# Will this change to a Trainium2 kernel pass its check?

The kernel runs 3 model parts in a row (ast, sdxl, stablelm) on the 8 cores of one Trainium2 chip. It is written with Tile and Bass and kept as a source tree under src/, which a build step joins into one file. The check builds it, runs it in the instruction-level simulator with the race detector on, and compares the outputs with a reference. The source before the change passes.

## The change

~~~diff
--- a/src/common/spreadffn.py
+++ b/src/common/spreadffn.py
@@ -64,7 +64,7 @@
     def total(b):
         n0, n1 = blocks[b]
         if b == len(blocks) - 1:
-            keep_warm(env, 10)
+            keep_warm(env, 4)
         ps = mem.bank([TOK, n1 - n0], F32)
         nc.tensor.matmul(ps[:], lhsT=env.ones[:, :TOK], rhs=row[:, n0:n1], start=True, stop=False)
         for r in range(CORES):
@@ -73,5 +73,5 @@
         stats.add(out[:, n0:n1])
         if extra:
             extra(b)
-    pipeline([(product, 0), (total, 1)], len(blocks))
+    pipeline([(product, 0), (total, 2)], len(blocks))
 
--- a/src/schedule.py
+++ b/src/schedule.py
@@ -24,7 +24,7 @@
     vectors = ast_layer.Vectors(env, first, rest)
     sdxl, lm = sdxl_layer.Layer(env, others), stablelm_layer.Layer(env, others)
     asts = [ast_layer.Layer(env, i, vectors) for i in range(2)]
-    env.stream.between = {1: first, 6: rest} | {8 + i: group for i, group in enumerate(others.split(2))}
+    env.stream.between = {1: first, 6: rest} | {11 + i: group for i, group in enumerate(others.split(2))}
     lm.folded.clear()
     x, stats = asts[0].attention(x, stats)
     mem.scope = "ast0"
~~~

## Review

The change lowers keep_warm from 10 to 4, delays total by one more step in the spread feed-forward pipeline, and moves the stream.between keys from 8 to 11. What do the product and total stages in src/common/spreadffn.py allocate and read?

~~~text
$ cat -n src/common/spreadffn.py | sed -n '1,78p'
1	from src.common.env import ACT, ALU, BF16, CORES, F32, P, TOK
2	from src.common.order import pipeline
3	from src.common.section import Section
4	from src.common.warm import keep_warm
5	HALF = TOK // 2
6	THIRDS = HALF // 16
7	TILES = CORES * TOK // P
8	DEPTH = 4
9	def share(env, hT, kt, places, busy):
10	    halves = []
11	    for a in range(2):
12	        half = env.net.region(places[a], CORES * kt * HALF).rearrange("p (r f) -> p r f", r=CORES)
13	        arrival = env.net.gather(half, hT[:, a].rearrange("p k t -> p (k t)"), "R p f -> S p R f")
14	        halves.append(half.rearrange("p r (k i t) -> p k i r t", k=kt, t=16))
15	    keep_warm(env, busy)
16	    return halves, arrival
17	def hidden(env, halves, places, kt, tiles, weights, cols, keys):
18	    nc, mem = env.nc, env.mem
19	    hid = mem.tile("hid", [P, tiles, TOK // 16, CORES, 16], BF16)
20	    banks = [[mem.bank([P, THIRDS, CORES * 16], F32) for _ in weights] for _ in range(DEPTH)]
21	    gelus = [mem.tile("gelu", [P, THIRDS, CORES * 16], F32) for _ in range(3)]
22	    biases = [cols[key] for key in keys]
23	    with Section(env, "hidden", ("pe", "act", "dve")) as s:
24	        for n, (a, m) in enumerate((a, m) for a in range(2) for m in range(tiles)):
25	            if n >= DEPTH:
26	                s.dve.wait(nc.tensor, n - DEPTH + 1)
27	            for w, ps in zip(weights, banks[n % DEPTH]):
28	                for k in range(kt):
29	                    last = nc.tensor.matmul(ps[:], lhsT=w.at(k, m * P, (m + 1) * P), rhs=halves[a][:, k], start=k == 0, stop=k == kt - 1)
30	                s.pe.did(last)
31	            (gate, up), gelu = banks[n % DEPTH], gelus[n % 3]
32	            s.pe.wait(nc.scalar, 2 * n + 1)
33	            if n >= 3:
34	                s.dve.wait(nc.scalar, n - 2)
35	            s.act.did(nc.scalar.activation(gelu[:], gate[:], ACT.Gelu_apprx_tanh, bias=biases[0][:, m : m + 1]))
36	            s.pe.wait(nc.vector, 2 * n + 2)
37	            s.act.wait(nc.vector, n + 1)
38	            out = hid[:, m, THIRDS * a : THIRDS * (a + 1)].rearrange("p i s t -> p i (s t)")
39	            s.dve.did(nc.vector.scalar_tensor_tensor(out, up[:], biases[1][:, m : m + 1], gelu[:], op0=ALU.add, op1=ALU.mult))
40	        s.pe.release(*(env.net.tiles[place] for place in places), *(slot for w in weights for _, _, slot in w.pieces))
41	        s.dve.release(hid, cols.tile, *(ps for pair in banks for ps in pair), *gelus)
42	    return hid
43	def down(env, x, row, hid, w, blocks, places, out, stats, extra=None, aside=None):
44	    nc, mem, tiles, got = env.nc, env.mem, hid.shape[1], {}
45	    def product(b):
46	        n0, n1 = blocks[b]
47	        part, banks = mem.tile("part", [P, TILES, n1 - n0], BF16), [mem.bank([P, n1 - n0], F32) for _ in range(TILES)]
48	        with Section(env, "down", ("pe", "act", "dve")) as s:
49	            for i, ps in enumerate(banks):
50	                for k in range(tiles):
51	                    last = nc.tensor.matmul(ps[:], lhsT=hid[:, k, i].rearrange("p s j -> p (s j)"), rhs=w.at(k, n0, n1), start=k == 0, stop=k == tiles - 1)
52	                s.pe.did(last)
53	                steps, engine = ((s.dve, nc.vector), (s.act, nc.scalar))[i % 2]
54	                s.pe.wait(engine, i + 1)
55	                steps.did(env.copy(part[:, i, :], ps[:], "act" if i % 2 else "dve"))
56	                steps.release(ps)
57	            s.act.release(part)
58	            s.dve.release(part)
59	            s.pe.release(hid, *(slot for _, _, slot in w.pieces))
60	        got[b] = env.net.region(places[b], CORES * (n1 - n0), rows=TOK).rearrange("p (r d) -> p r d", r=CORES)
61	        env.net.scatter(got[b], part[:], "R (S j) i d -> S (i j) R d", j=16)
62	        if aside:
63	            aside(b)
64	    def total(b):
65	        n0, n1 = blocks[b]
66	        if b == len(blocks) - 1:
67	            keep_warm(env, 10)
68	        ps = mem.bank([TOK, n1 - n0], F32)
69	        nc.tensor.matmul(ps[:], lhsT=env.ones[:, :TOK], rhs=row[:, n0:n1], start=True, stop=False)
70	        for r in range(CORES):
71	            nc.tensor.matmul(ps[:], lhsT=env.ident[:TOK, :TOK], rhs=got[b][:, r, :], start=False, stop=r == CORES - 1)
72	        nc.vector.tensor_tensor(out[:, n0:n1], ps[:], x[:, n0:n1], op=ALU.add)
73	        stats.add(out[:, n0:n1])
74	        if extra:
75	            extra(b)
76	    pipeline([(product, 0), (total, 1)], len(blocks))
~~~

The first read of spreadffn.py showed the lag and the region use. Which layers run in which order in src/schedule.py, and what are the groups first, rest and others?

~~~text
$ cat -n src/schedule.py | sed -n '1,75p'
1	from src.ast import layer as ast_layer
2	from src.ast.config import D as AST_D
3	from src.common import acttables, consts, plan
4	from src.common.arena import Arena
5	from src.common.env import BF16, F32, SBUF_BYTES, TOK, Env
6	from src.common.exchange import Net
7	from src.common.small import Small
8	from src.common.stream import Stream
9	from src.sdxl import layer as sdxl_layer
10	from src.sdxl.config import D as SDXL_D
11	from src.stablelm import layer as stablelm_layer
12	from src.stablelm.config import D as LM_D
13	def run(stack, tc, ins, outs):
14	    env = Env(tc, ins, outs)
15	    mem = env.mem = Arena(stack, tc, plan.buffers(), plan.stages(), plan.LATE)
16	    env.stream = Stream(env, mem.early_end, SBUF_BYTES)
17	    print("weight ring:", SBUF_BYTES - mem.early_end, "bytes, later", SBUF_BYTES - mem.late_end)
18	    env.net = Net(env, stack, plan.REGIONS, plan.RESULTS, plan.EXCHANGES)
19	    stack.enter_context(tc.manual_schedule())
20	    acttables.use(env, acttables.EXP)
21	    first, rest, others = Small(env, "small0"), Small(env, "small1"), Small(env, "small2")
22	    consts.build(env)
23	    x, stats = ast_layer.enter(env)
24	    vectors = ast_layer.Vectors(env, first, rest)
25	    sdxl, lm = sdxl_layer.Layer(env, others), stablelm_layer.Layer(env, others)
26	    asts = [ast_layer.Layer(env, i, vectors) for i in range(2)]
27	    env.stream.between = {1: first, 6: rest} | {8 + i: group for i, group in enumerate(others.split(2))}
28	    lm.folded.clear()
29	    x, stats = asts[0].attention(x, stats)
30	    mem.scope = "ast0"
31	    x, stats = asts[0].ffn(x, stats, mem.tile("x_end", [TOK, AST_D], F32))
32	    x, stats = asts[1].attention(x, stats)
33	    lm.scoped(lm.tables.prepare)
34	    mem.scope = "ast"
35	    y0 = mem.tile("y0", [TOK, SDXL_D], BF16)
36	    for cols in (sdxl.cols, lm.cols):
37	        cols.get(next(iter(cols.at)))
38	    _, stats = asts[1].ffn(x, stats, y0, again=(slice(0, 384), slice(384, 512)))
39	    mem.scope = "lm"
40	    y1 = mem.tile("x2", [TOK, LM_D], BF16)
41	    def at_gates():
42	        env.net.result("y0", y0[:, :AST_D], outs[0])()
43	        lm.scoped(lm.load)
44	    stats = sdxl.run(
45	        y0, stats, y1, at_queries=lambda: lm.scoped(lm.tables.build),
46	        at_gates=at_gates, aside=lm.aside)
47	    lm.run(y1, stats, lambda: env.net.result("y1", y1[:, :SDXL_D], outs[1]))
~~~

The schedule read showed stream.between holding first at 1, rest at 6 and the groups of others from 8 on. What does Stream do with the count and with the between entries in src/common/stream.py?

~~~text
$ cat -n src/common/stream.py | sed -n '1,80p'
1	from src.common.env import BF16, P
2	from src.common.order import after
3	ALIGN = 64
4	class Weight:
5	    def __init__(self, pieces):
6	        self.pieces, self.given = pieces, []
7	    def at(self, k, c0, c1, step=1):
8	        for (k0, k1, n0, n1), view, _ in self.pieces:
9	            if k0 <= k < k1 and n0 <= c0 and c1 <= n1:
10	                return view[:, k - k0, c0 - n0 : c1 - n0 : step]
11	        raise KeyError((k, c0, c1))
12	    def slots(self, c0, c1):
13	        return [slot for (_, _, n0, n1), _, slot in self.pieces if n0 < c1 and c0 < n1]
14	    def finished(self, column):
15	        ready = [slot for (_, _, _, n1), _, slot in self.pieces if n1 <= column and slot not in self.given]
16	        self.given += ready
17	        return ready
18	class Stream:
19	    def __init__(self, env, base, end, in_flight=3):
20	        self.env, self.base, self.end, self.head = env, base, end, base
21	        self.sems = [env.tc.alloc_semaphore("stream%d" % i) for i in range(in_flight)]
22	        self.count, self.gates, self.between = 0, [], {}
23	    def place(self, size):
24	        size = -(-size // ALIGN) * ALIGN
25	        if self.head + size > self.end:
26	            self.head = self.base
27	        at, self.head = self.head, self.head + size
28	        return at
29	    def narrow(self, base):
30	        self.base, self.head = base, max(self.head, base)
31	    def load(self, dram, cuts, run=None):
32	        env, kt = self.env, dram.shape[0] // P
33	        run = run or kt
34	        tiled = dram.rearrange("(r p i) n -> p r i n", p=P, i=run)
35	        pieces = []
36	        for k0, k1, n0, n1 in cuts:
37	            n = (k1 - k0) * (n1 - n0)
38	            slot = env.mem.pool.tile([P, n], BF16, name="w", offset=self.place(2 * n))
39	            view = slot[:].rearrange("p (k n) -> p k n", k=k1 - k0)
40	            if run == kt:
41	                    src = tiled[:, 0, k0:k1, n0:n1]
42	            else:
43	                view = slot[:].rearrange("p (r i n) -> p r i n", i=run, n=n1 - n0)
44	                src = tiled[:, k0 // run : k1 // run, :, n0:n1]
45	            sem = self.sems[self.count % len(self.sems)]
46	            self.count += 1
47	            with env.tc.tile_critical(name="stream", done={(sem, 16): [slot[:]]}):
48	                for marker in self.gates:
49	                    after(env, env.tc.active_crit_inst, marker)
50	                env.nc.sync.dma_start(out=view, in_=src).then_inc(sem, 16)
51	            self.gates = []
52	            if self.count in self.between:
53	                self.between.pop(self.count).issue(env.nc.sync)
54	            pieces.append(((k0, k1, n0, n1), slot[:].rearrange("p (k n) -> p k n", k=k1 - k0), slot))
55	        return Weight(pieces)
56	    def load_again(self, dram, full, kt, n):
57	        env, rest = self.env, dram.shape[0] - full * kt
58	        slot = env.mem.pool.tile([P, kt, n], BF16, name="w", offset=self.place(2 * kt * n))
59	        env.nc.gpsimd.memset(slot[64:], 0.0)
60	        sem = self.sems[self.count % len(self.sems)]
61	        self.count += 1
62	        with env.tc.tile_critical(name="stream", done={(sem, 32): [slot[:]]}):
63	            env.nc.sync.dma_start(out=slot[:full], in_=dram[: full * kt, :].rearrange("(p k) n -> p k n", k=kt)).then_inc(sem, 16)
64	            env.nc.sync.dma_start(out=slot[full : full + 1, :rest, :], in_=dram[full * kt :, :].unsqueeze(0)).then_inc(sem, 16)
65	        return Weight([((0, kt, 0, n), slot[:], slot)])
66	    def hold_for(self, marker):
67	        self.gates.append(marker)
~~~

stream.py showed that between entries are issued only inside load, after count is raised, and that load_again raises count without a look at between. Which lines of src hold spreadffn, small groups, load calls or stream users, to find callers and the load count?

~~~text
$ grep -rnE 'spreadffn\.|stream\.|load_again|Small|\.issue|split\(' src
src/sdxl/self_attention.py:7:    load = lambda name, cuts: env.stream.load(env.ins["sdxl_w_" + name], cuts)
src/sdxl/memory.py:12:        self.w_k, self.w_v = (env.stream.load(env.ins["sdxl_w_c" + n][:, bass.ds(first, WIDE)], [(0, MEM_KT, 0, WIDE)]) for n in "kv")
src/sdxl/ffn.py:7:    env.stream.narrow(env.mem.late_end)
src/sdxl/ffn.py:8:    weights = [env.stream.load(env.ins["sdxl_w_" + n], UP_CUTS) for n in ("gate", "up")]
src/sdxl/ffn.py:9:    w_down = env.stream.load(env.ins["sdxl_w_down"], DOWN_CUTS, run=1)
src/sdxl/ffn.py:10:    hT = env.mem.tile("hT", [P, 2, KT, spreadffn.HALF], BF16)
src/sdxl/ffn.py:13:    halves, arrival = spreadffn.share(env, hT, KT, PLACES, ARRIVAL)
src/sdxl/ffn.py:14:    env.stream.hold_for(arrival)
src/sdxl/ffn.py:16:    hid = spreadffn.hidden(env, halves, PLACES, KT, MINE // P, weights, cols, ("b_gate", "b_up"))
src/sdxl/ffn.py:20:    spreadffn.down(env, x, row, hid, w_down, DOWN_BLOCKS, DOWN_PLACES, out, stats, lambda b: b in again and stats.add(again[b]), aside)
src/sdxl/cross_attention.py:6:    w_q, w_o = (env.stream.load(env.ins["sdxl_w_c" + n], SQUARE_CUTS) for n in "qo")
src/schedule.py:7:from src.common.small import Small
src/schedule.py:21:    first, rest, others = Small(env, "small0"), Small(env, "small1"), Small(env, "small2")
src/schedule.py:27:    env.stream.between = {1: first, 6: rest} | {8 + i: group for i, group in enumerate(others.split(2))}
src/common/stream.py:53:                self.between.pop(self.count).issue(env.nc.sync)
src/common/stream.py:56:    def load_again(self, dram, full, kt, n):
src/common/selfattention.py:22:    env.stream.hold_for(arrivals[0])
src/common/small.py:1:class Small:
src/common/small.py:8:    def split(self, n):
src/common/small.py:11:            group = Small(self.env, "%s_%d" % (self.name, i))
src/ast/attention.py:7:    load = lambda name: env.stream.load(env.ins["ast_w_" + name][i], WHOLE)
src/ast/ffn.py:10:    w_up = env.stream.load(ins["ast_w_up"][i], UP_CUTS)
src/ast/ffn.py:11:    w_down = env.stream.load(ins["ast_w_down"][i], DOWN_CUTS, run=1)
src/build.py:31:            out |= {(a.asname or a.name).split(".")[0] for a in n.names}
src/build.py:50:            ours = isinstance(n, ast.ImportFrom) and (n.level or (n.module or "").split(".")[0] == "src")
src/build.py:51:            ours = ours or isinstance(n, ast.Import) and any(a.name.split(".")[0] == "src" for a in n.names)
src/build.py:101:                    short = (a.asname or a.name).split(".")[0]
src/build.py:111:            line = self.text.split("\n")[n.lineno - 1].encode()
src/build.py:146:        lines = [x.encode() for x in self.text.rstrip("\n").split("\n")]
src/stablelm/layer.py:20:        self.w_o = self.env.stream.load(self.env.ins["stablelm_w_o"], CUTS, run=PAIRS)
src/stablelm/fold.py:19:            first = env.stream.load(w[:SRC, :], [(0, KT, 0, MINE)])
src/stablelm/fold.py:20:            again = env.stream.load_again(w[SRC:, :], FULL, KT, MINE)
~~~

spreadffn.py line 4 imports keep_warm from src/common/warm.py. How many banks does a keep_warm call take from the ring?

~~~text
$ cat -n src/common/warm.py | sed -n '1,20p'
1	from src.common.env import F32, P
2	def keep_warm(env, n, ring="one"):
3	    ps = env.mem.bank([P, 512], F32, ring=ring)
4	    for _ in range(n):
5	        env.nc.tensor.matmul(ps[:], lhsT=env.ident[:], rhs=env.fuel[:], start=True, stop=True)
~~~

warm.py showed one bank for each keep_warm whatever its count. Who adds loads to the groups and who reads their tiles?

~~~text
$ grep -rnE 'others|small\b|group|\.add\(|Columns|class Layer|class Vectors|cols\b|WHOLE|HIDDEN =|CUTS =|^D =|KT =' src
src/sdxl/self_attention.py:5:def run(env, x, stats, source, cols, row):
src/sdxl/self_attention.py:12:    norm.to_features(env, x, D, stats, EPS, cols["g_a"], cols["b_a"], hT)
src/sdxl/config.py:1:D = 1280
src/sdxl/config.py:2:KT = D // 128
src/sdxl/config.py:4:HIDDEN = 5120
src/sdxl/config.py:7:MEM_KT = MEM_D // 128
src/sdxl/config.py:17:SQUARE_CUTS = [(k, k + 5, n, n + D // 2) for n in (0, D // 2) for k in (0, 5)]
src/sdxl/config.py:18:UP_CUTS = [(0, 5, 0, MINE), (5, 10, 0, MINE)]
src/sdxl/config.py:19:DOWN_CUTS = [(0, 3, 0, D), (3, 5, 0, D)]
src/sdxl/layer.py:2:from src.common.vectors import Columns, row
src/sdxl/layer.py:5:class Layer:
src/sdxl/layer.py:6:    def __init__(self, env, small):
src/sdxl/layer.py:10:        self.cols = Columns(env, small, pick("g_a", "b_a", "g_c", "b_c", "g_m", "b_m"), pick("b_gate", "b_up"))
src/sdxl/layer.py:11:        self.rows = {n: row(env, small, ins["sdxl_" + n], n) for n in ("b_o", "b_co", "b_down")}
src/sdxl/layer.py:13:        env, cols, rows, self.env.mem.scope = self.env, self.cols, self.rows, "sdxl"
src/sdxl/layer.py:16:        x, stats = self_attention.run(env, x, stats, source, cols, rows["b_o"])
src/sdxl/layer.py:18:        x, stats = cross_attention.run(env, x, stats, source, cols, rows["b_co"])
src/sdxl/layer.py:19:        return ffn.run(env, x, stats, cols, rows["b_down"], out, at_gates, aside)
src/sdxl/plan.py:7:        ("cols", 4 * 70, 1, "setup", "sdxl.gate_up"), ("direct", 2 * 60, 1, "setup", "sdxl.norm"), ("packed", 2 * P, 1, "setup", "sdxl.norm"),
src/sdxl/ffn.py:6:def run(env, x, stats, cols, row, out, at_gates, aside):
src/sdxl/ffn.py:11:    norm.to_features(env, x, D, stats, EPS, cols["g_m"], cols["b_m"], hT[:].rearrange("p a k t -> p k a t"))
src/sdxl/ffn.py:16:    hid = spreadffn.hidden(env, halves, PLACES, KT, MINE // P, weights, cols, ("b_gate", "b_up"))
src/sdxl/ffn.py:20:    spreadffn.down(env, x, row, hid, w_down, DOWN_BLOCKS, DOWN_PLACES, out, stats, lambda b: b in again and stats.add(again[b]), aside)
src/sdxl/cross_attention.py:4:def run(env, x, stats, source, cols, row):
src/sdxl/cross_attention.py:8:    norm.to_features(env, x, D, stats, EPS, cols["g_c"], cols["b_c"], hT)
src/schedule.py:7:from src.common.small import Small
src/schedule.py:21:    first, rest, others = Small(env, "small0"), Small(env, "small1"), Small(env, "small2")
src/schedule.py:25:    sdxl, lm = sdxl_layer.Layer(env, others), stablelm_layer.Layer(env, others)
src/schedule.py:27:    env.stream.between = {1: first, 6: rest} | {8 + i: group for i, group in enumerate(others.split(2))}
src/schedule.py:36:    for cols in (sdxl.cols, lm.cols):
src/schedule.py:37:        cols.get(next(iter(cols.at)))
src/common/norm.py:13:            self.add(x[:, c * d // n : (c + 1) * d // n])
src/common/spreadffn.py:17:def hidden(env, halves, places, kt, tiles, weights, cols, keys):
src/common/spreadffn.py:22:    biases = [cols[key] for key in keys]
src/common/spreadffn.py:41:        s.dve.release(hid, cols.tile, *(ps for pair in banks for ps in pair), *gelus)
src/common/spreadffn.py:73:        stats.add(out[:, n0:n1])
src/common/small.py:9:        groups = []
src/common/small.py:11:            group = Small(self.env, "%s_%d" % (self.name, i))
src/common/small.py:12:            group.loads, group.plain = self.loads[i : i + n], True
src/common/small.py:13:            groups.append(group)
(112 lines in all)
~~~

The grep of stream users showed the load of ast weights through WHOLE in src/ast/attention.py line 7. In which order are the ast attention weights loaded, and how many does one layer load?

~~~text
$ cat -n src/ast/attention.py | sed -n '1,40p'
1	from src.ast.config import BUSY, D, EPS, KT, REGIONS, WHOLE
2	from src.common import norm, selfattention
3	from src.common.env import BF16, F32, P, TOK
4	from src.common.warm import keep_warm
5	def run(env, i, x, stats, cols, late, rows):
6	    mem = env.mem
7	    load = lambda name: env.stream.load(env.ins["ast_w_" + name][i], WHOLE)
8	    weights = {n: load(n) for n in "kvq"}
9	    hT = mem.tile("hT", [P, KT, TOK], BF16)
10	    norm.to_features(env, x, D, stats, EPS, cols["g_a"], cols["b_a"], hT, busy=8 if i else 4)
11	    return selfattention.run(
12	        env, hT, x, KT, weights, REGIONS[i], mem.tile("x_mid", [TOK, D], F32), rows["b_o"], busy=BUSY[i], late=False,
13	        at_end=lambda: keep_warm(env, 4, ring="spare"), biases=cols, bias_v=lambda: late["b_v"], later=lambda: load("o"))
~~~

small.py lines 9-13 showed that split gives plain groups of two loads. The stablelm layer is built in schedule.py line 25 with others, and its w_o load is at src/stablelm/layer.py line 20. Which loads does it add?

~~~text
$ cat -n src/stablelm/layer.py | sed -n '1,60p'
1	from src.common.vectors import Columns
2	from src.stablelm import attention, enter, qkv
3	from src.stablelm.config import CUTS, KT, PAIRS
4	from src.stablelm.fold import Folded
5	from src.stablelm.out import Output
6	from src.stablelm.tables import Tables
7	from src.common.warm import keep_warm
8	FOLDS = 3 * KT
9	class Layer:
10	    def __init__(self, env, small):
11	        self.env, env.mem.scope, self.folds = env, "lm", 0
12	        self.cols = Columns(env, small, {}, {n: env.ins["stablelm_" + n] for n in ("b_q", "b_k", "b_v")})
13	        self.folded, self.tables = Folded(env, small), Tables(env, small)
14	    def scoped(self, work):
15	        before, self.env.mem.scope = self.env.mem.scope, "lm"
16	        work()
17	        self.env.mem.scope = before
18	    def load(self):
19	        self.folded.load()
20	        self.w_o = self.env.stream.load(self.env.ins["stablelm_w_o"], CUTS, run=PAIRS)
21	    def aside(self, n):
22	        if n == 0:
23	            self.scoped(self.folded.weights)
24	        for u in range(FOLDS // 2 * n, FOLDS // 2 * (n + 1)) if n < 2 else ():
25	            self.scoped(lambda: self.folded.fold(u))
26	    def run(self, x, stats, send_y1):
27	        env, t, self.env.mem.scope = self.env, self.tables, "lm"
28	        halves, slices = enter.run(env, x, stats)
29	        store_y1 = send_y1()
30	        self.cols.get("b_q")
31	        bias = self.folded.biases(self.cols.tile[:])
32	        keep_warm(env, 10)
33	        outs = qkv.run(env, self.folded.tile, halves, bias, t)
34	        store_y1()
35	        attention.run(env, *outs, t, Output(env, self.w_o, slices, t).tile)
~~~

The stablelm layer hands small to Tables, and lm.tables.prepare runs in schedule.py line 33 after the second ast attention. How many loads does src/stablelm/tables.py add, and which tiles do prepare and build read?

~~~text
$ cat -n src/stablelm/tables.py | sed -n '1,60p'
1	from src.common.env import ALU, BF16, F32, P, TOK
2	from src.stablelm.config import NEVER, OWN, TOKENS, TURN, WIDE
3	class Tables:
4	    def __init__(self, env, small):
5	        self.env, self.angles = env, env.mem.tile("angles", [TOK, 4, 2, TURN], BF16)
6	        whole = TOKENS // TOK
7	        for j, name in enumerate(("stablelm_cos", "stablelm_sin")):
8	            src = env.ins[name]
9	            small.add(self.angles, self.angles[:, :whole, j, :], src[: TOK * whole, :].rearrange("(i t) c -> t i c", t=TOK))
10	            small.add(self.angles, self.angles[: TOKENS - TOK * whole, whole, j, :], src[TOK * whole :, :])
11	    def prepare(self):
12	        env, nc, mem = self.env, self.env.nc, self.env.mem
13	        self.pick = mem.tile("pick", [TOK, P + OWN + P], BF16)
14	        nc.gpsimd.memset(self.pick[:], 0.0)
15	        nc.gpsimd.affine_select(
16	            out=self.pick[:], in_=self.pick[:], compare_op=ALU.not_equal, fill=1.0, base=2 * P - 1, pattern=[[-2, P + OWN + P]], channel_multiplier=1)
17	        self.swap = mem.tile("swap", [P, P], BF16)
18	        nc.gpsimd.memset(self.swap[:], 0.0)
19	        for at in (0, 64):
20	            nc.gpsimd.tensor_copy(self.swap[:, at : at + TURN], env.ident[:, at + TURN : at + 2 * TURN])
21	            nc.gpsimd.tensor_copy(self.swap[:, at + TURN : at + 2 * TURN], env.ident[:, at : at + TURN])
22	        mask = mem.tile("mask32", [P, P], F32)
23	        nc.gpsimd.memset(mask[:], 0.0)
24	        nc.gpsimd.affine_select(out=mask[:], in_=mask[:], compare_op=ALU.is_ge, fill=NEVER, base=0, pattern=[[-1, P]], channel_multiplier=1)
25	        self.mask = mem.tile("mask", [P, P], BF16)
26	        nc.gpsimd.tensor_copy(self.mask[:], mask[:])
27	        self.wide = mem.tile("wide", [TOK, 4, 2, P], BF16)
28	        nc.gpsimd.memset(self.wide[:, :, 0, :], 1.0)
29	        nc.gpsimd.memset(self.wide[:, :, 1, :], 0.0)
30	        last = TOKENS % TOK
31	        for tiles, n in ((slice(0, 3), TOK), (slice(3, 4), last)):
32	            for at in (0, 64):
33	                cos, sin = self.angles[:n, tiles, 0, :], self.angles[:n, tiles, 1, :]
34	                for half in (0, TURN):
35	                    nc.gpsimd.tensor_copy(self.wide[:n, tiles, 0, at + half : at + half + TURN], cos)
36	                nc.gpsimd.tensor_scalar(self.wide[:n, tiles, 1, at : at + TURN], sin, -1.0, None, op0=ALU.mult)
37	                nc.gpsimd.tensor_copy(self.wide[:n, tiles, 1, at + TURN : at + 2 * TURN], sin)
38	    def build(self):
39	        env, nc, mem = self.env, self.env.nc, self.env.mem
40	        self.cos, self.sin = mem.tile("cosT", [P, WIDE], BF16), mem.tile("sinT", [P, WIDE], BF16)
41	        nc.vector.memset(self.cos[:, TOKENS:], 0.0)
42	        nc.vector.memset(self.sin[:, TOKENS:], 0.0)
43	        for j, out in enumerate((self.cos, self.sin)):
44	            ps = mem.bank([P, 4, TOK], BF16)
45	            for i in range(4):
46	                n = min(TOKENS - TOK * i, TOK)
47	                nc.tensor.transpose(ps[:, i, :n], self.wide[:n, i, j, :], env.ident[:n, :n])
48	            nc.vector.tensor_copy(out[:, :TOKENS], ps[:].rearrange("p i t -> p (i t)")[:, :TOKENS])
~~~

The stablelm layer hands small to Folded. How many loads does src/stablelm/fold.py add, and what do clear, weights and fold write, read and allocate?

~~~text
$ cat -n src/stablelm/fold.py | sed -n '1,70p'
1	from src.common.env import ALU, BF16, F32, P
2	from src.stablelm.config import AGAIN, FULL, KT, MINE, PAIRS, SRC
3	REST = AGAIN - FULL * KT
4	class Folded:
5	    def __init__(self, env, small):
6	        mem, self.env = env.mem, env
7	        self.vectors = mem.tile("g_b", [P, 2, 2, KT], BF16)
8	        for j, name in enumerate(("stablelm_g_a", "stablelm_b_a")):
9	            v = env.ins[name]
10	            small.add(self.vectors, self.vectors[:, j, 0, :], v[:SRC].rearrange("(p k) -> p k", p=P))
11	            small.add(self.vectors, self.vectors[:FULL, j, 1, :], v[SRC : SRC + FULL * KT].rearrange("(p k) -> p k", k=KT))
12	            small.add(self.vectors, self.vectors[FULL : FULL + 1, j, 1, :REST], v[SRC + FULL * KT :].unsqueeze(0))
13	    def clear(self):
14	        self.env.nc.vector.memset(self.vectors[:], 0.0)
15	    def load(self):
16	        env, self.parts = self.env, []
17	        for n in "qkv":
18	            w = env.ins["stablelm_w_" + n]
19	            first = env.stream.load(w[:SRC, :], [(0, KT, 0, MINE)])
20	            again = env.stream.load_again(w[SRC:, :], FULL, KT, MINE)
21	            self.parts.append((first, again))
22	    def weights(self):
23	        env, mem = self.env, self.env.mem
24	        self.gains = mem.tile("gains", [P, 2, KT], F32)
25	        env.nc.vector.tensor_copy(self.gains[:], self.vectors[:, 0])
26	        self.tile = mem.tile("folded", [P, 3, KT, MINE], BF16)
27	    def fold(self, u):
28	        (which, k), nc = divmod(u, KT), self.env.nc
29	        first, again = self.parts[which]
30	        out = self.tile[:, which, k, :]
31	        t = self.env.mem.tile("scaled", [P, MINE], F32)
32	        nc.vector.tensor_scalar(t[:], first.at(k, 0, MINE), self.gains[:, 0, k : k + 1], None, op0=ALU.mult)
33	        nc.vector.scalar_tensor_tensor(out, again.at(k, 0, MINE), self.gains[:, 1, k : k + 1], t[:], op0=ALU.mult, op1=ALU.add)
34	    def biases(self, cols):
35	        env, nc, mem = self.env, self.env.nc, self.env.mem
36	        ps, out = mem.bank([P, 3 * PAIRS], F32), mem.tile("bias", [P, 3 * PAIRS], F32)
37	        for which, parts in enumerate(self.parts):
38	            for m in range(PAIRS):
39	                for j, part in enumerate(parts):
40	                    for k in range(KT):
41	                        nc.tensor.matmul(
42	                            ps[:, which * PAIRS + m : which * PAIRS + m + 1], lhsT=part.at(k, m * P, (m + 1) * P), rhs=self.vectors[:, 1, j, k : k + 1],
43	                            start=j == 0 and k == 0, stop=j == 1 and k == KT - 1)
44	        nc.vector.tensor_tensor(out[:], ps[:], cols, op=ALU.add)
45	        return out
~~~

The ast load lists use WHOLE, UP_CUTS and DOWN_CUTS. Which values of D, KT, HIDDEN and WHOLE in src/ast/config.py give the number of pieces?

~~~text
$ cat -n src/ast/config.py | sed -n '1,20p'
1	LAYERS = 2
2	D = 768
3	KT = D // 128
4	HEADS = 12
5	HIDDEN = 3072
6	EPS = 1e-5
7	BUSY = (8, 20)
8	SHARDS = {"ast_x": (("core_a", "core_b", "hbm"), None)}
9	REGIONS = [("r0a", "r0b", "r1a", "r1b"), ("r2a", "r2b", "r3a", "r3b")]
10	WHOLE = [(0, KT, 0, D // 2), (0, KT, D // 2, D)]
11	UP_CUTS = [(0, KT, n, n + D) for n in range(0, HIDDEN, D)]
12	DOWN_CUTS = [(k, k + KT, 0, D) for k in range(0, HIDDEN // 128, KT)]
~~~

With 24 loads from the read lines (8 and 3 sdxl, 3, 6 and 4 stablelm) split makes twelve groups, keys 11 to 22. Hazards: late small loads, part reuse. How many copies of part exist, and from which stage are the target tiles of the small loads placed?

~~~text
$ grep -rnE '"(part|direct|packed|b_o|b_co|b_down|g_b|angles|scaled|gains|folded|wide|x2|y0|hid|x_cross)"|STAGES' src
src/sdxl/layer.py:11:        self.rows = {n: row(env, small, ins["sdxl_" + n], n) for n in ("b_o", "b_co", "b_down")}
src/sdxl/layer.py:16:        x, stats = self_attention.run(env, x, stats, source, cols, rows["b_o"])
src/sdxl/layer.py:18:        x, stats = cross_attention.run(env, x, stats, source, cols, rows["b_co"])
src/sdxl/layer.py:19:        return ffn.run(env, x, stats, cols, rows["b_down"], out, at_gates, aside)
src/sdxl/plan.py:3:STAGES = ["sdxl." + s for s in ("norm", "qkv", "attend", "out", "cq", "cross", "co", "gate_up", "down")]
src/sdxl/plan.py:7:        ("cols", 4 * 70, 1, "setup", "sdxl.gate_up"), ("direct", 2 * 60, 1, "setup", "sdxl.norm"), ("packed", 2 * P, 1, "setup", "sdxl.norm"),
src/sdxl/plan.py:8:        ("b_o", 2 * D, 1, "setup", "sdxl.out"), ("b_co", 2 * D, 1, "setup", "sdxl.co"), ("b_down", 2 * D, 1, "setup", "sdxl.down"),
src/sdxl/plan.py:11:        ("x_self", 4 * D, 1, "sdxl.out", "sdxl.co"), ("x_cross", 4 * D, 1, "sdxl.co", "sdxl.down"),
src/sdxl/plan.py:17:        ("hid", 2 * MINE // P * CORES * TOK, 1, "sdxl.gate_up", "sdxl.down"),
src/sdxl/plan.py:19:        ("part", 2 * 6 * 512, 2, "sdxl.down", "sdxl.down"), 
src/sdxl/cross_attention.py:14:    return residual.add_product(env, x, row, w_o, mixT, KT, D, mem.tile("x_cross", [TOK, D], F32))
src/schedule.py:35:    y0 = mem.tile("y0", [TOK, SDXL_D], BF16)
src/schedule.py:40:    y1 = mem.tile("x2", [TOK, LM_D], BF16)
src/schedule.py:42:        env.net.result("y0", y0[:, :AST_D], outs[0])()
src/common/spreadffn.py:19:    hid = mem.tile("hid", [P, tiles, TOK // 16, CORES, 16], BF16)
src/common/spreadffn.py:47:        part, banks = mem.tile("part", [P, TILES, n1 - n0], BF16), [mem.bank([P, n1 - n0], F32) for _ in range(TILES)]
src/common/plan.py:11:RESULTS = {"y0": (768, 768), "y1": (768, 1280)}
src/common/plan.py:14:    return ["setup", *ast_plan.STAGES, *sdxl_plan.STAGES, *stablelm_plan.STAGES]
src/common/vectors.py:14:            self.direct = mem.tile("direct", [P, n - self.turned_n], BF16)
src/common/vectors.py:20:            self.packed = mem.tile("packed", [self.turned_n, P], BF16)
src/ast/layer.py:17:        self.rows = {n: row(env, rest, env.ins["ast_" + n], n) for n in ("b_o", "b_down")}
src/ast/layer.py:22:        self.rows = {n: tile[:, i * D : (i + 1) * D] for n, tile in vectors.rows.items()} | {"tile": vectors.rows["b_down"]}
src/ast/plan.py:3:STAGES = ["ast%d.%s" % (i, s) for i in range(LAYERS) for s in ("norm", "qkv", "attend", "out", "up", "down")]
src/ast/plan.py:6:        ("ast", "x_in"): (2 * D, 1, "setup", "ast0.out"), ("ast", "y0"): (2 * 1280, 1, "ast1.down", "sdxl.gate_up"),
src/ast/plan.py:8:        ("ast", "direct"): (2 * 24, 1, "setup", "ast0.norm"), ("ast", "packed"): (2 * 128, 1, "setup", "ast0.norm"), ("ast", "cols"): (4 * 48, 1, "setup", "ast1.qkv"),
src/ast/plan.py:9:        ("ast_late", "direct"): (2 * 36, 1, "setup", "ast0.out"), ("ast_late", "packed"): (2 * 128, 1, "setup", "ast0.out"), ("ast_late", "cols"): (4 * 84, 1, "setup", "ast1.down"),
src/ast/plan.py:10:        ("ast_late", "b_o"): (4 * D, 1, "setup", "ast1.out"), ("ast_late", "b_down"): (4 * D, 1, "setup", "ast1.down"),
src/ast/plan.py:20:            ("hid", 2 * HIDDEN // 128 * TOK, 1, s + "up", s + "down"),
src/ast/attention.py:12:        env, hT, x, KT, weights, REGIONS[i], mem.tile("x_mid", [TOK, D], F32), rows["b_o"], busy=BUSY[i], late=False,
src/ast/ffn.py:14:    bias, row, blocks = cols["b_up"], rows["b_down"], project.blocks(D)
src/ast/ffn.py:16:    hid = mem.tile("hid", [P, TILES, TOK], BF16)
src/stablelm/tables.py:5:        self.env, self.angles = env, env.mem.tile("angles", [TOK, 4, 2, TURN], BF16)
src/stablelm/tables.py:27:        self.wide = mem.tile("wide", [TOK, 4, 2, P], BF16)
src/stablelm/plan.py:3:STAGES = ["lm." + s for s in ("norm", "qkv", "attend")]
src/stablelm/plan.py:7:        ("cols", 4 * 6, 1, "setup", "lm.qkv"), ("packed", 2 * P, 1, "setup", "lm.qkv"), ("bias", 4 * 6, 1, "lm.norm", "lm.qkv"),
src/stablelm/plan.py:8:        ("g_b", 2 * 4 * KT, 1, "setup", "lm.qkv"), ("gains", 4 * 2 * KT, 1, "sdxl.gate_up", "sdxl.down"),
src/stablelm/plan.py:9:        ("folded", 2 * 3 * KT * MINE, 1, "sdxl.gate_up", "lm.qkv"), ("scaled", 4 * MINE, 3, "sdxl.gate_up", "sdxl.down"),
src/stablelm/plan.py:11:        ("cosT", 2 * WIDE, 1, setup, "lm.qkv"), ("sinT", 2 * WIDE, 1, setup, "lm.qkv"), ("angles", 128, 1, "setup", "sdxl.norm"), ("wide", 16 * P, 1, setup, "sdxl.cq"),
src/stablelm/plan.py:12:        ("x2", 2 * D, 1, "sdxl.down", "lm.attend"), ("z", 2 * SRC, 1, "lm.norm", "lm.norm"), ("zT", 2 * KT * OWN, 1, "lm.norm", "lm.qkv"),
src/stablelm/fold.py:7:        self.vectors = mem.tile("g_b", [P, 2, 2, KT], BF16)
(43 lines in all)
~~~

sdxl/plan.py line 19 shows two copies of part, so block 2 overwrites the part of block 0. Does the changed kernel pass the check?

## Verdict

1. The change raises the lag of total from one step to two, shortens keep_warm and moves twelve plain small groups from keys 8-19 to 11-22.
2. Small loads: an ast layer loads k, v, q and o in two pieces each and four up and four down pieces, so layer one starts at 17 and its q ends at 22. The first readers, tables.prepare (schedule.py line 33) and cols.get (line 37), follow. load_again, which ignores between, comes later. Closed.
3. keep_warm takes one bank whatever its count (warm.py line 3). Closed.
4. The weightiest risk: part has two copies (sdxl/plan.py line 19), and block 2 overwrites that of block 0. Formerly the PE passed the arrival wait of total 0 before product 2; now it does not. No line read proves that the overwrite waits, so this is open but weighed as safe.

Forecast: passes.

## The check

~~~text
tile_stack_ast_sdxl_stablelm.py: 43 modules, 1467 lines
Relative error of output 0 in the simulator: 3.846e-03
Relative error of output 1 in the simulator: 4.673e-03
Relative error of output 2 in the simulator: 4.828e-03
1 passed
~~~

## What the pass rests on

The check showed that the changed kernel passes, with errors of 3.846e-03, 4.673e-03 and 4.828e-03. The pass does not show why. Does the safety of the moved small loads rest on the last key, 22, standing before lm.tables.prepare in trace order?

The order guarded is that of the last small group, both stablelm_sin loads into angles, before lm.tables.prepare (schedule.py line 33). Loads before prepare count 24: 16 for layer zero, 6 for k, v, q and 2 for o. Starting at 14, twelve groups end at key 25, the first up piece of layer one, after prepare. GpSimd should then read the sin half of angles before anything has written it.

~~~diff
--- a/src/schedule.py
+++ b/src/schedule.py
@@ -24,7 +24,7 @@
     vectors = ast_layer.Vectors(env, first, rest)
     sdxl, lm = sdxl_layer.Layer(env, others), stablelm_layer.Layer(env, others)
     asts = [ast_layer.Layer(env, i, vectors) for i in range(2)]
-    env.stream.between = {1: first, 6: rest} | {11 + i: group for i, group in enumerate(others.split(2))}
+    env.stream.between = {1: first, 6: rest} | {14 + i: group for i, group in enumerate(others.split(2))}
     lm.folded.clear()
     x, stats = asts[0].attention(x, stats)
     mem.scope = "ast0"
~~~

Likely a bad read: a GpSimd instruction of Tables.prepare should be reported for reading uninitialized bytes of angles.

~~~text
tile_stack_ast_sdxl_stablelm.py: 43 modules, 1467 lines
E   concourse.bass_interp.WorkerFailure: Worker process crashed during simulation: 1 (exit code 1), 2 (exit code 1), 3 (exit code 1), 4 (exit code 1), 5 (exit code 1), 6 (exit code 1), 7 (exit code 1), 8 (exit code 1)
E   Worker 1 raised RuntimeError: Attempt to read data for sbuf tensor angles_152 (id: 37) accessed memory that's uninitialized [len(self.mem_ids) = 351]
E   caused by RuntimeError: in instruction I-1872: OpDebugInfo(OpDebugInfoData { op_name: None, tensorizer_id: None, filename: Some("tile_stack_ast_sdxl_stablelm.py"), lineno: Some(1241), bass_funcname: Some("stablelm_tables__Tables.prepare"), kernel_name: Some("test_tile_stack_ast_sdxl_stablelm:timed_kernel"), 
E   (The other workers' errors are in this exception's `raised`, and on stderr.)
1 failed
~~~

## Why

In src/schedule.py the moved keys put the last small group, the two stablelm_sin loads into angles, at stream count 22, the last q piece of the second ast attention, ahead of lm.tables.prepare. With the first key raised to 14 and nothing else altered, that group falls at count 25, in the second ast feed-forward, after prepare. That run failed with an uninitialized read of angles in Tables.prepare; the printed message does not name the half. The runs do not isolate the longer lag of total or the shorter keep_warm in src/common/spreadffn.py, and what protects part when block 2 refills the copy of block 0 stayed unproved. In these versions, the kernel held where the last angles loads were issued before Tables.prepare, at counts 19 and 22, and failed where they came after it, at 25.

Read before the verdict: src/common/spreadffn.py:1-78, src/schedule.py:1-75, src/common/stream.py:1-80, src/common/warm.py:1-20, src/ast/attention.py:1-40, src/stablelm/layer.py:1-60, src/stablelm/tables.py:1-60, src/stablelm/fold.py:1-70, src/ast/config.py:1-20.
